# Will this change to a Trainium2 kernel pass its check?

The kernel runs 3 model parts in a row (vith, stable3, phimoe) on the 8 cores of one Trainium2 chip. It is written with Tile and Bass and kept as a source tree under src/, which a build step joins into one file. The check builds it, runs it in the instruction-level simulator with the race detector on, and compares the outputs with a reference. The source before the change passes.

## The change

~~~diff
--- a/src/common/consts.py
+++ b/src/common/consts.py
@@ -8,7 +8,7 @@
     "sel": (1024, (128, 2, 32), BF, 0, 7),
     "cols": (1152, (128, 117), BF, 0, 7),
     "colf": (1408, (128, 117), F32, 0, 7),
-    "eps": (1888, (128, 1), F32, 0, 7),
+    "eps": (1888, (128, 2), F32, 0, 7),
     "st": (1920, (128, 3, 4, 6), F32, 0, 7),
     "mv": (2208, (128, 3, 8), F32, 0, 7),
     "rcp": (2304, (128, 2, 8), F32, 0, 7),
@@ -26,7 +26,8 @@
     pool.memset(t.qk[:], 1.0).then_inc(s.cst, 1)
     pool.affine_select(t.upper[:], t.zero[:], pattern=[[-1, 128]], compare_op=OP.is_ge, fill=1.0, base=0, channel_multiplier=1)
     pool.memset(t.one_all[:], 1.0).then_inc(s.cst, 1)
-    dve.memset(t.eps[:], EPS)
+    dve.memset(t.eps[:, 0:1], EPS)
+    dve.memset(t.eps[:, 1:2], -0.5)
     dve.memset(t.one_row[:], 1.0)
     dve.memset(t.sel[:], 0.0)
     dve.memset(t.v[:, :, :, 80:81], 1.0).then_inc(s.cst_d, 1)
--- a/src/common/norm.py
+++ b/src/common/norm.py
@@ -1,49 +1,22 @@
-from concourse import mybir
-from src.common.types import EPS, FN, OP
-I32, GUESS, STEPS = mybir.dt.int32, 0x5F3759DF, 13
+from src.common.types import EPS, OP
 def part(k, n, x, rows, width, quarters):
     w = width // 4
     for i in quarters:
         op = k.dve.bn_stats(k.t.st[rows, n % 3, i, :], x[:, i * w : (i + 1) * w])
     return op
-def spread(k, n, r, rows, last):
-    s, dve, act = k.s, k.dve, k.act
+def root(k, n, rows, last):
+    s, dve = k.s, k.dve
     st, mv = k.t.st[rows, n % 3], k.t.mv[rows, n % 3]
     last.then_inc(s.n_st, 1)
     dve.wait_ge(s.n_st, n + 1)
     dve.bn_aggr(mv[:, 0:2], st[:]).then_inc(s.n_ag, 1)
-    act.wait_ge(s.n_ag, r + 1)
-    act.activation(mv[:, 2:3], mv[:, 1:2], FN.Sqrt, bias=k.t.eps[rows]).then_inc(s.n_sd, 1)
-def center(k, n, r, x, rows, out):
-    s, dve = k.s, k.dve
+    k.pool.wait_ge(s.n_ag, n + 1)
+    mv = k.t.mv[:, n % 3]
+    k.pool.tensor_tensor(mv[:, 3:4], mv[:, 1:2], k.t.eps[:, 0:1], OP.add).then_inc(s.n_sd, 1)
+    k.pool.wait_ge(s.n_sd, n + 1)
+    k.pool.tensor_tensor(mv[:, 2:3], mv[:, 3:4], k.t.eps[:, 1:2], OP.pow).then_inc(s.n_rs, 1)
+def center(k, n, x, rows, out):
     mv = k.t.mv[rows, n % 3]
-    dve.wait_ge(s.n_sd, r + 1)
-    dve.reciprocal(mv[:, 3:4], mv[:, 2:3]).then_inc(s.n_rs, 1)
-    dve.wait_ge(s.n_rs, r + 1)
-    dve.tensor_scalar(out, x, mv[:, 0:1], mv[:, 3:4], OP.subtract, OP.mult).then_inc(s.n_xn, 1)
-def newton(k, n, m, rows, last):
-    s, dve = k.s, k.dve
-    st, mv = k.t.st[rows, n % 3], k.t.mv[rows, n % 3]
-    var, v, y, t = (mv[:, i : i + 1] for i in range(1, 5))
-    done = m * STEPS
-    last.then_inc(s.n_st, 1)
-    dve.wait_ge(s.n_st, n + 1)
-    dve.bn_aggr(mv[:, 0:2], st[:]).then_inc(s.nw, 1)
-    dve.wait_ge(s.nw, done + 1)
-    dve.tensor_scalar(v, var, EPS, None, OP.add).then_inc(s.nw, 1)
-    dve.wait_ge(s.nw, done + 2)
-    dve.tensor_scalar(t.bitcast(I32), v.bitcast(I32), 1, None, OP.logical_shift_right).then_inc(s.nw, 1)
-    dve.wait_ge(s.nw, done + 3)
-    dve.tensor_scalar(y.bitcast(I32), t.bitcast(I32), -1.0, float(GUESS), OP.mult, OP.add).then_inc(s.nw, 1)
-    for i in range(3):
-        dve.wait_ge(s.nw, done + 4 + 3 * i)
-        dve.scalar_tensor_tensor(t, y, y, v, OP.mult, OP.mult).then_inc(s.nw, 1)
-        dve.wait_ge(s.nw, done + 5 + 3 * i)
-        dve.tensor_scalar(t, t, -0.5, 1.5, OP.mult, OP.add).then_inc(s.nw, 1)
-        dve.wait_ge(s.nw, done + 6 + 3 * i)
-        dve.tensor_tensor(y, y, t, OP.mult).then_inc(s.nw, 1)
-def apply(k, n, m, x, rows, out):
-    mv = k.t.mv[rows, n % 3]
-    k.dve.wait_ge(k.s.nw, (m + 1) * STEPS)
-    k.dve.tensor_scalar(out, x, mv[:, 0:1], mv[:, 3:4], OP.subtract, OP.mult).then_inc(k.s.n_xn, 1)
+    k.dve.wait_ge(k.s.n_rs, n + 1)
+    k.dve.tensor_scalar(out, x, mv[:, 0:1], mv[:, 2:3], OP.subtract, OP.mult).then_inc(k.s.n_xn, 1)
 
--- a/src/common/sems.py
+++ b/src/common/sems.py
@@ -3,7 +3,7 @@
     "d_full", "d_free",
     "cst", "cst_d",
     "colf", "wsc", "wsq",
-    "n_st", "n_ag", "n_sd", "n_rs", "n_xn", "nw",
+    "n_st", "n_ag", "n_sd", "n_rs", "n_xn",
     "rv",
     "cb_a", "cb_d",
     "rp",
--- a/src/common/warm.py
+++ b/src/common/warm.py
@@ -8,5 +8,5 @@
     for _ in range(count):
         k.pe.matmul(k.pd[d % 2][:, 0, :], k.t.eye[:], data, start=True, stop=True)
 def table(k, fn):
-    k.act.activation(k.t.mv[:, 0, 7:8], k.t.eps[:], fn)
+    k.act.activation(k.t.mv[:, 0, 7:8], k.t.eps[:, 0:1], fn)
 
--- a/src/phimoe/norm.py
+++ b/src/phimoe/norm.py
@@ -5,8 +5,8 @@
     k.dve.wait_ge(k.s.a_free, after_a)
     return norm.part(k, n, k.t.y1[ROWS, :2048], ROWS, 2048, [c])
 def send(k, n, last):
-    norm.newton(k, n, 1, ROWS, last)
-    norm.apply(k, n, 1, k.t.y1[ROWS, :2048], ROWS, k.t.h[ROWS, :])
+    norm.root(k, n, ROWS, last)
+    norm.center(k, n, k.t.y1[ROWS, :2048], ROWS, k.t.h[ROWS, :])
     k.pool.wait_ge(k.s.n_xn, n + 1)
     push(k, k.t.hall[:], k.t.h[ROWS, :], k.s.r_h, k.s.t_h, repeat="R (i p) n -> S (R p) i n", sizes={"i": 2})
 
--- a/src/vith/embed.py
+++ b/src/vith/embed.py
@@ -5,9 +5,10 @@
 def stats(k, t):
     n = N[f"x{t}"]
     k.dve.wait_ge(k.s.ld[n % 16], 16 * (n // 16 + 1))
-    norm.spread(k, t, t, ROWS, norm.part(k, t, k.t.xs[:, t], ROWS, 1280, range(4)))
-def center(k, t):
-    norm.center(k, t, t, k.t.xs[:, t], ROWS, k.t.xn[:, t % 2])
+    norm.root(k, t, ROWS, norm.part(k, t, k.t.xs[:, t], ROWS, 1280, range(4)))
+def center(k, t, after_a):
+    k.dve.wait_ge(k.s.a_full, after_a)
+    norm.center(k, t, k.t.xs[:, t], ROWS, k.t.xn[:, t % 2])
 def flip_tile(k, t, a):
     s, pe, act = k.s, k.pe, k.act
     pe.wait_ge(s.n_xn, t + 1)
--- a/src/vith/finish.py
+++ b/src/vith/finish.py
@@ -24,13 +24,8 @@
     rows = slice(32 * u, 32 * u + 32)
     k.dve.wait_ge(k.s.d_free, after_d)
     x, out = k.t.y0[rows, :], k.t.n1[rows, :]
-    last = norm.part(k, n, x, rows, 1280, range(4))
-    if g == 0:
-        norm.newton(k, n, 0, rows, last)
-        norm.apply(k, n, 0, x, rows, out)
-    else:
-        norm.spread(k, n, n - 1, rows, last)
-        norm.center(k, n, n - 1, x, rows, out)
+    norm.root(k, n, rows, norm.part(k, n, x, rows, 1280, range(4)))
+    norm.center(k, n, x, rows, out)
 def flip_group(k, n, g, d):
     s, T, u = k.s, k.t, GROUPS[g]
     rows = slice(32 * u, 32 * u + 32)
--- a/src/vith/norm2.py
+++ b/src/vith/norm2.py
@@ -10,8 +10,8 @@
     k.dve.wait_ge(k.s.d_free, after_d)
     return norm.part(k, n, k.t.x1[:], ROWS, 1280, range(2 * c, 2 * c + 2))
 def rows(k, n, last):
-    norm.spread(k, n, n, ROWS, last)
-    norm.center(k, n, n, k.t.x1[:], ROWS, k.t.h2[:])
+    norm.root(k, n, ROWS, last)
+    norm.center(k, n, k.t.x1[:], ROWS, k.t.h2[:])
 def add_bias(k, n):
     s, T, pool = k.s, k.t, k.pool
     pool.wait_ge(s.ld[N["b_down"] % 16], 16 * (N["b_down"] // 16 + 1))
--- a/src/vith/order.py
+++ b/src/vith/order.py
@@ -22,19 +22,18 @@
     for t in range(2):
         embed.stats(k, t)
     for t in range(2):
-        embed.center(k, t)
+        embed.center(k, t, 0)
     prep.to_float(k, 0, 20, N["b_a"], 1)
     prep.scale_weights(k, k.dve, "kv", range(6), k.s.wsc)
     prep.scale_weights(k, k.act, "kv", range(6, 10), k.s.wsc)
     exchange.hello(k)
-    out_proj.add_bias(k)
     a = d = 0
     flipped, held = [], []
     for t in range(TILES):
         a = embed.flip_tile(k, t, a)
         flipped.append(a)
         if 0 < t < 5:
-            embed.center(k, t + 1)
+            embed.center(k, t + 1, flipped[t - 1])
         if t == 4:
             prep.scale_weights(k, k.dve, "q", range(10), k.s.wsq)
         if t in (0, 4):
@@ -48,6 +47,7 @@
             embed.stats(k, t + 2)
         if t >= 2:
             a = qkv.columns(k, "kv", t - 2, a, held[t - 2])
+    out_proj.add_bias(k)
     a = qkv.project(k, "kv", 5, a, flipped[5])
     held.append(a)
     a = qkv.columns(k, "kv", 4, a, held[4])
~~~

## Review

The diff moves the root of the norm onto pool and shifts out_proj.add_bias in src/vith/order.py. What order do the engines' instructions take in that file, and which calls still pass the norm helpers?

~~~text
$ cat -n src/vith/order.py | sed -n '1,80p'
1	from src.common import consts, exchange, warm
2	from src.common.stream import N
3	from src.common.types import FN
4	from src.phimoe import load as phimoe_load
5	from src.phimoe import route
6	from src.stable3 import load as stable3_load
7	from src.stable3 import qkv as qkv3
8	from src.stable3 import weights
9	from src.vith import attend, embed, finish, load, mlp, norm2, out_proj, prep, qkv
10	from src.vith.config import GROUPS, HID, TILES
11	def front(k):
12	    load.first(k)
13	    load.second(k)
14	    stable3_load.small(k)
15	    phimoe_load.early(k)
16	    load.output(k)
17	    stable3_load.early(k)
18	    load.third(k)
19	    consts.make(k)
20	    warm.start(k, 80)
21	    consts.make_sel(k)
22	    for t in range(2):
23	        embed.stats(k, t)
24	    for t in range(2):
25	        embed.center(k, t)
26	    prep.to_float(k, 0, 20, N["b_a"], 1)
27	    prep.scale_weights(k, k.dve, "kv", range(6), k.s.wsc)
28	    prep.scale_weights(k, k.act, "kv", range(6, 10), k.s.wsc)
29	    exchange.hello(k)
30	    out_proj.add_bias(k)
31	    a = d = 0
32	    flipped, held = [], []
33	    for t in range(TILES):
34	        a = embed.flip_tile(k, t, a)
35	        flipped.append(a)
36	        if 0 < t < 5:
37	            embed.center(k, t + 1)
38	        if t == 4:
39	            prep.scale_weights(k, k.dve, "q", range(10), k.s.wsq)
40	        if t in (0, 4):
41	            part = "q" if t else "kv"
42	            d = prep.bias_row(k, part, d)
43	            prep.bias_row_out(k, part, d - 1)
44	        if t >= 1:
45	            a = qkv.project(k, "kv", t - 1, a, flipped[t - 1])
46	            held.append(a)
47	        if t + 2 < 6:
48	            embed.stats(k, t + 2)
49	        if t >= 2:
50	            a = qkv.columns(k, "kv", t - 2, a, held[t - 2])
51	    a = qkv.project(k, "kv", 5, a, flipped[5])
52	    held.append(a)
53	    a = qkv.columns(k, "kv", 4, a, held[4])
54	    a = qkv.project(k, "q", 0, a, 0)
55	    a = qkv.columns(k, "kv", 5, a, held[5])
56	    return a, d
57	MAXIMA = {1: [(0, 0)], 2: [(0, 1)], 3: [(0, 2), (1, 0)], 4: [(0, 3), (1, 1)], 5: [(0, 4)]}
58	def attention(k, a, d):
59	    cols = []
60	    for t in range(TILES):
61	        rows = a if t else a - 1
62	        if t < 5:
63	            a = qkv.project(k, "q", t + 1, a, 0)
64	        a = qkv.columns(k, "q", t, a, rows)
65	        cols.append(a)
66	        for h, i in MAXIMA.get(t, []):
67	            d = attend.row_max(k, h, i, d, cols[t - 1])
68	        if t == 4:
69	            d = attend.lift_half(k, 0, 0, d, d - 1)
70	    warm.table(k, FN.Exp)
71	    d = attend.row_max(k, 0, 5, d, a)
72	    d = attend.row_max(k, 1, 2, d, a)
73	    first = d = attend.lift_half(k, 0, 1, d, d - 1)
74	    d = attend.row_max(k, 1, 3, d, a)
75	    prep.to_float(k, 20, 45, N["b_down"], 2)
76	    prep.to_float(k, 45, 117, N["b_p"], 3)
77	    for j in range(3):
78	        a = attend.weights(k, 0, j, a, first)
79	        if j < 2:
80	            d = attend.row_max(k, 1, 4 + j, d, a - 1)
~~~

Lines 23 to 50 of src/vith/order.py show stats(0), stats(1), then centers, with stats(t+2) after center(t+1). From the names in the diff: who else uses eps, mv, n_sd, n_rs, n_ag, nw, the spread, center, newton and apply helpers, or the rebuilt numbering over all of src?

~~~text
$ grep -rnE '\beps\b|\bmv\b|n_sd|n_rs|n_ag|\bnw\b|norm\.|n_st|n_xn|embed\.(center|stats)|newton|spread|warm\.table|add_bias' src
src/stable3/order.py:39:        warm.table(k, FN.Exp)
src/stable3/order.py:82:                last = phimoe_norm.quarter(k, 9, c, a)
src/stable3/order.py:85:        phimoe_norm.send(k, 9, last)
src/common/norm.py:7:        op = k.dve.bn_stats(k.t.st[rows, n % 3, i, :], x[:, i * w : (i + 1) * w])
src/common/norm.py:9:def spread(k, n, r, rows, last):
src/common/norm.py:11:    st, mv = k.t.st[rows, n % 3], k.t.mv[rows, n % 3]
src/common/norm.py:12:    last.then_inc(s.n_st, 1)
src/common/norm.py:13:    dve.wait_ge(s.n_st, n + 1)
src/common/norm.py:14:    dve.bn_aggr(mv[:, 0:2], st[:]).then_inc(s.n_ag, 1)
src/common/norm.py:15:    act.wait_ge(s.n_ag, r + 1)
src/common/norm.py:16:    act.activation(mv[:, 2:3], mv[:, 1:2], FN.Sqrt, bias=k.t.eps[rows]).then_inc(s.n_sd, 1)
src/common/norm.py:19:    mv = k.t.mv[rows, n % 3]
src/common/norm.py:20:    dve.wait_ge(s.n_sd, r + 1)
src/common/norm.py:21:    dve.reciprocal(mv[:, 3:4], mv[:, 2:3]).then_inc(s.n_rs, 1)
src/common/norm.py:22:    dve.wait_ge(s.n_rs, r + 1)
src/common/norm.py:23:    dve.tensor_scalar(out, x, mv[:, 0:1], mv[:, 3:4], OP.subtract, OP.mult).then_inc(s.n_xn, 1)
src/common/norm.py:24:def newton(k, n, m, rows, last):
src/common/norm.py:26:    st, mv = k.t.st[rows, n % 3], k.t.mv[rows, n % 3]
src/common/norm.py:27:    var, v, y, t = (mv[:, i : i + 1] for i in range(1, 5))
src/common/norm.py:29:    last.then_inc(s.n_st, 1)
src/common/norm.py:30:    dve.wait_ge(s.n_st, n + 1)
src/common/norm.py:31:    dve.bn_aggr(mv[:, 0:2], st[:]).then_inc(s.nw, 1)
src/common/norm.py:32:    dve.wait_ge(s.nw, done + 1)
src/common/norm.py:33:    dve.tensor_scalar(v, var, EPS, None, OP.add).then_inc(s.nw, 1)
src/common/norm.py:34:    dve.wait_ge(s.nw, done + 2)
src/common/norm.py:35:    dve.tensor_scalar(t.bitcast(I32), v.bitcast(I32), 1, None, OP.logical_shift_right).then_inc(s.nw, 1)
src/common/norm.py:36:    dve.wait_ge(s.nw, done + 3)
src/common/norm.py:37:    dve.tensor_scalar(y.bitcast(I32), t.bitcast(I32), -1.0, float(GUESS), OP.mult, OP.add).then_inc(s.nw, 1)
src/common/norm.py:39:        dve.wait_ge(s.nw, done + 4 + 3 * i)
src/common/norm.py:40:        dve.scalar_tensor_tensor(t, y, y, v, OP.mult, OP.mult).then_inc(s.nw, 1)
src/common/norm.py:41:        dve.wait_ge(s.nw, done + 5 + 3 * i)
src/common/norm.py:42:        dve.tensor_scalar(t, t, -0.5, 1.5, OP.mult, OP.add).then_inc(s.nw, 1)
src/common/norm.py:43:        dve.wait_ge(s.nw, done + 6 + 3 * i)
src/common/norm.py:44:        dve.tensor_tensor(y, y, t, OP.mult).then_inc(s.nw, 1)
src/common/norm.py:46:    mv = k.t.mv[rows, n % 3]
src/common/norm.py:47:    k.dve.wait_ge(k.s.nw, (m + 1) * STEPS)
src/common/norm.py:48:    k.dve.tensor_scalar(out, x, mv[:, 0:1], mv[:, 3:4], OP.subtract, OP.mult).then_inc(k.s.n_xn, 1)
src/common/warm.py:11:    k.act.activation(k.t.mv[:, 0, 7:8], k.t.eps[:], fn)
src/common/sections.py:3:        "eye low lowT one_row sel cols colf eps st mv rcp upper one_all zero b_qkv row_qkv hT xn w_raw w_qkv xs qk v "
src/common/sections.py:8:        "eye low lowT one_row sel eps st mv rcp x1 part inbox y0 n1 nT row3 cs sn angles w3 alln hn w_o3 P3a P3b part3 y1 "
(73 lines in all)
~~~

The grep listed the matching lines of src/common/norm.py and was cut at 40 of 73 lines, so the list of callers is incomplete. The changed root works over mv[:, n % 3], all partitions. Which row ranges do the vith tiles use in src/vith/config.py, imported at line 10 of order.py?

~~~text
$ cat -n src/vith/config.py | sed -n '1,30p'
1	KT, TILES = 10, 6
2	HID = 5
3	GROUPS = (1, 2, 0)
~~~

config.py holds GROUPS but no row range. The diff moves eps to two columns at 1888 and changes consts.make: where do colf, eps, st and mv lie, which engine fills which tile, and is mv initialised?

~~~text
$ cat -n src/common/consts.py | sed -n '1,60p'
1	from src.common.types import AX, BF, EPS, F32, NEG, OP
2	COLS = {"g_a": (0, 10), "b_a": (10, 10), "g_m": (20, 10), "b_m": (30, 10), "b_up": (40, 5), "g_s": (45, 20), "b_s": (65, 20), "g_p": (85, 16), "b_p": (101, 16)}
3	TENSORS = {
4	    "eye": (0, (128, 128), BF, 0, 7),
5	    "low": (256, (128, 128), BF, 0, 7),
6	    "lowT": (512, (128, 128), BF, 0, 7),
7	    "one_row": (768, (1, 128), BF, 0, 7),
8	    "sel": (1024, (128, 2, 32), BF, 0, 7),
9	    "cols": (1152, (128, 117), BF, 0, 7),
10	    "colf": (1408, (128, 117), F32, 0, 7),
11	    "eps": (1888, (128, 1), F32, 0, 7),
12	    "st": (1920, (128, 3, 4, 6), F32, 0, 7),
13	    "mv": (2208, (128, 3, 8), F32, 0, 7),
14	    "rcp": (2304, (128, 2, 8), F32, 0, 7),
15	    "upper": (7840, (128, 128), BF, 0, 7),
16	    "one_all": (8096, (128, 128), BF, 0, 7),
17	    "zero": (8384, (128, 128), F32, 0, 0),
18	}
19	def make(k):
20	    t, s, dve, pool = k.t, k.s, k.dve, k.pool
21	    pool.memset(t.zero[:], 0.0).then_inc(s.cst, 1)
22	    pool.wait_ge(s.cst, 1)
23	    pool.affine_select(t.eye[:], t.zero[:], pattern=[[-1, 128]], compare_op=OP.not_equal, fill=1.0, base=0, channel_multiplier=1).then_inc(s.cst, 1)
24	    pool.affine_select(t.low[:], t.zero[:], pattern=[[-1, 128]], compare_op=OP.is_ge, fill=NEG, base=0, channel_multiplier=1)
25	    pool.affine_select(t.lowT[:], t.zero[:], pattern=[[1, 128]], compare_op=OP.is_ge, fill=NEG, base=0, channel_multiplier=-1)
26	    pool.memset(t.qk[:], 1.0).then_inc(s.cst, 1)
27	    pool.affine_select(t.upper[:], t.zero[:], pattern=[[-1, 128]], compare_op=OP.is_ge, fill=1.0, base=0, channel_multiplier=1)
28	    pool.memset(t.one_all[:], 1.0).then_inc(s.cst, 1)
29	    dve.memset(t.eps[:], EPS)
30	    dve.memset(t.one_row[:], 1.0)
31	    dve.memset(t.sel[:], 0.0)
32	    dve.memset(t.v[:, :, :, 80:81], 1.0).then_inc(s.cst_d, 1)
33	def make_sel(k):
34	    t, s, dve = k.t, k.s, k.dve
35	    dve.wait_ge(s.cst, 2)
36	    dve.wait_ge(s.cst_d, 1)
37	    with k.nc.allow_low_precision("sums of 0 and 1"):
38	        for i in range(2):
39	            op = dve.tensor_reduce(t.sel[:, i, i * 16 : i * 16 + 16], t.eye[:].rearrange("p (r q) -> p q r", q=16), AX.X, OP.add)
40	    op.then_inc(s.cst_d, 1)
41	def col(k, name, j, rows=slice(0, 128)):
42	    return k.t.colf[rows, COLS[name][0] + j : COLS[name][0] + j + 1]
~~~

config.py line 3 gives GROUPS = (1, 2, 0) but no row range. consts.py lines 10 to 13 place colf at 1408 (468 bytes, end 1876), eps at 1888, st at 1920; make writes no mv. Which calls and row ranges use the norm outside src/common?

~~~text
$ grep -rnE 'ROWS =|import .*ROWS|finish\.|norm2\.|out_proj\.add_bias|norm\.(part|spread|center|newton|apply)|s\.n_(xn|sd|rs|ag|st)|GROUPS' src
src/stable3/order.py:62:        d = vith_finish.flip_group(k, 8, 1, d)
src/stable3/order.py:65:        vith_finish.send_rows(k, y0, 1, 2)
src/stable3/order.py:67:    vith_finish.norm_group(k, 8, 1, 0)
src/stable3/order.py:74:    vith_finish.send_rows(k, y0, 0, 1)
src/stable3/order.py:80:            a = finish.fold_first(k, h, a)
src/stable3/order.py:84:        finish.give_credit(k, a)
src/stable3/order.py:88:    finish.send_first(k, y1, *rows)
src/common/norm.py:12:    last.then_inc(s.n_st, 1)
src/common/norm.py:13:    dve.wait_ge(s.n_st, n + 1)
src/common/norm.py:14:    dve.bn_aggr(mv[:, 0:2], st[:]).then_inc(s.n_ag, 1)
src/common/norm.py:15:    act.wait_ge(s.n_ag, r + 1)
src/common/norm.py:16:    act.activation(mv[:, 2:3], mv[:, 1:2], FN.Sqrt, bias=k.t.eps[rows]).then_inc(s.n_sd, 1)
src/common/norm.py:20:    dve.wait_ge(s.n_sd, r + 1)
src/common/norm.py:21:    dve.reciprocal(mv[:, 3:4], mv[:, 2:3]).then_inc(s.n_rs, 1)
src/common/norm.py:22:    dve.wait_ge(s.n_rs, r + 1)
src/common/norm.py:23:    dve.tensor_scalar(out, x, mv[:, 0:1], mv[:, 3:4], OP.subtract, OP.mult).then_inc(s.n_xn, 1)
src/common/norm.py:29:    last.then_inc(s.n_st, 1)
src/common/norm.py:30:    dve.wait_ge(s.n_st, n + 1)
src/common/norm.py:48:    k.dve.tensor_scalar(out, x, mv[:, 0:1], mv[:, 3:4], OP.subtract, OP.mult).then_inc(k.s.n_xn, 1)
src/vith/config.py:3:GROUPS = (1, 2, 0)
src/vith/norm2.py:7:from src.vith.config import GROUPS
src/vith/norm2.py:8:ROWS = slice(0, 96)
src/vith/norm2.py:11:    return norm.part(k, n, k.t.x1[:], ROWS, 1280, range(2 * c, 2 * c + 2))
src/vith/norm2.py:13:    norm.spread(k, n, n, ROWS, last)
src/vith/norm2.py:14:    norm.center(k, n, n, k.t.x1[:], ROWS, k.t.h2[:])
src/vith/norm2.py:18:    pool.wait_ge(s.n_xn, n + 1)
src/vith/norm2.py:22:    pe.wait_ge(s.n_xn, n + 1)
src/vith/norm2.py:44:    for u, recv in zip(GROUPS, ((s.r_h20, s.r_h21), (s.r_h22, s.r_h22), (s.r_h23, s.r_h23))):
src/vith/order.py:10:from src.vith.config import GROUPS, HID, TILES
src/vith/order.py:30:    out_proj.add_bias(k)
src/vith/order.py:107:        last = norm2.half(k, 6, c, d)
src/vith/order.py:108:    norm2.rows(k, 6, last)
src/vith/order.py:109:    norm2.add_bias(k, 6)
src/vith/order.py:111:    a, d = norm2.columns(k, 6, a, d)
src/vith/order.py:112:    norm2.send(k, a, d)
src/vith/order.py:118:    d = finish.fold_group(k, g, d)
src/vith/order.py:119:    finish.give_credit(k, g, d)
src/vith/order.py:122:    for g, u in enumerate(GROUPS):
src/vith/order.py:127:                    d = finish.flip_group(k, 7, 0, d)
src/vith/order.py:145:                    finish.norm_group(k, 7, 0, d)
(68 lines in all)
~~~

The caller list above was cut at 40 of 68 lines. The diff rewrites the norm of a group in src/vith/finish.py, with rows 32 * u to 32 * u + 31. Which semaphores order the groups, and which norm numbers and flip waits do they take?

~~~text
$ cat -n src/vith/finish.py | sed -n '1,60p'
1	from src.common import norm
2	from src.common.exchange import GAIN, credit, push
3	from src.common.flip import blocks, flip
4	from src.common.fold import fold
5	from src.vith.config import GROUPS
6	def fold_group(k, g, d):
7	    s, T = k.s, k.t
8	    u = GROUPS[g]
9	    rows = slice(32 * u, 32 * u + 32)
10	    k.pe.wait_ge(s.cst_d, 2)
11	    k.dve.wait_ge(s.xo, 2)
12	    add, out = (lambda c, x=x: x[rows, 320 * c : 320 * c + 320] for x in (T.x1, T.y0))
13	    return fold(k, d, T.inbox[:, 1 - g % 2], 0, 320, (s.r_in0, s.r_in1)[g % 2], 2 * GAIN * (g // 2 + 1), add, out)
14	def give_credit(k, g, after_d):
15	    k.pool.wait_ge(k.s.d_free, after_d)
16	    if g == 0:
17	        credit(k, k.s.cr0)
18	def send_rows(k, y0, u, groups):
19	    dst = y0[256 * u : 256 * (u + groups), :].rearrange("(i r p) n -> i r p n", r=8, p=16)
20	    src = k.t.y0[32 * u : 32 * (u + groups), :]
21	    push(k, dst, src, (k.s.r_y00, k.s.r_y01)[u > 0], k.s.t_y, repeat="R (i p) n -> S i R p n", sizes={"i": 2 * groups})
22	def norm_group(k, n, g, after_d):
23	    u = GROUPS[g]
24	    rows = slice(32 * u, 32 * u + 32)
25	    k.dve.wait_ge(k.s.d_free, after_d)
26	    x, out = k.t.y0[rows, :], k.t.n1[rows, :]
27	    last = norm.part(k, n, x, rows, 1280, range(4))
28	    if g == 0:
29	        norm.newton(k, n, 0, rows, last)
30	        norm.apply(k, n, 0, x, rows, out)
31	    else:
32	        norm.spread(k, n, n - 1, rows, last)
33	        norm.center(k, n, n - 1, x, rows, out)
34	def flip_group(k, n, g, d):
35	    s, T, u = k.s, k.t, GROUPS[g]
36	    rows = slice(32 * u, 32 * u + 32)
37	    out = blocks(k.pd[d % 2], 10, 32)
38	    k.pe.wait_ge(s.n_xn, n + 1)
39	    k.pe.wait_ge(s.d_free, max(d - 1, 0))
40	    flip(k, out, T.n1[:], rows, range(10), 10).then_inc(s.d_full, 1)
41	    k.dve.wait_ge(s.d_full, d + 1)
42	    k.dve.tensor_copy(T.nT[:, g], out).then_inc(s.d_free, 1)
43	    k.pool.wait_ge(s.d_free, d + 1)
44	    push(k, T.alln[:, g], T.nT[:, g], (s.r_n1, s.r_n2)[g], s.t_n, repeat="R p j n -> S p R j n")
45	    return d + 1
~~~

The grep showed norm calls 6 (rows 0 to 95), 7 and 8, while its list was cut again. Line 145 of src/vith/order.py makes norm 7 (group index 0), whose root would go to pool. What stands ahead of and behind it on pool, and on act or DVE?

~~~text
$ cat -n src/vith/order.py | sed -n '80,156p'
80	            d = attend.row_max(k, 1, 4 + j, d, a - 1)
81	    d = attend.lift_half(k, 1, 0, d, d - 1)
82	    a = attend.weights(k, 0, 3, a, first)
83	    second = d = attend.lift_half(k, 1, 1, d, d - 1)
84	    for j in range(4, 6):
85	        a = attend.weights(k, 0, j, a, first)
86	    held = a
87	    for j in range(6):
88	        a = attend.weights(k, 1, j, a, second)
89	        if j < 3:
90	            d = attend.values(k, 0, (2 * j, 2 * j + 1), d, held)
91	        elif j == 3:
92	            d = attend.values(k, 1, (0, 1, 2), d, a - 1)
93	        else:
94	            d = attend.values(k, 1, (j - 1,), d, a - 1)
95	    d = attend.values(k, 1, (5,), d, a)
96	    return a, d
97	def owner(k, a, d):
98	    out_proj.send_mix(k, d)
99	    for j in range(2):
100	        weights.combine(k, j)
101	    a, d = out_proj.flip_mix(k, a, d)
102	    after = a, d
103	    for j in range(2, 7):
104	        weights.combine(k, j)
105	    for c in range(2):
106	        d = out_proj.project(k, c, d, *after)
107	        last = norm2.half(k, 6, c, d)
108	    norm2.rows(k, 6, last)
109	    norm2.add_bias(k, 6)
110	    d = weights.bias_part(k, 0, d)
111	    a, d = norm2.columns(k, 6, a, d)
112	    norm2.send(k, a, d)
113	    warm.table(k, FN.Gelu_apprx_tanh)
114	    d = weights.bias_part(k, 1, d)
115	    phimoe_load.middle(k, d)
116	    return a, d
117	def fold(k, g, d):
118	    d = finish.fold_group(k, g, d)
119	    finish.give_credit(k, g, d)
120	    return d
121	def mlp_groups(k, a, d):
122	    for g, u in enumerate(GROUPS):
123	        for tiles in (range(0, 1), range(1, 2)) if g == 0 else (range(0, 2),):
124	            for f in range(HID):
125	                a = mlp.up(k, g, u, f, a, tiles)
126	                if g == 2 and f == 2:
127	                    d = finish.flip_group(k, 7, 0, d)
128	        if g == 0:
129	            for j in range(7, 10):
130	                weights.combine(k, j)
131	        after = a
132	        if g == 2:
133	            stable3_load.late(k, a)
134	            phimoe_load.middle_b(k)
135	        if g == 1:
136	            route.choose(k, d)
137	            d = route.places(k, d)
138	        if g == 2:
139	            d = route.first_pass(k, d)
140	        for i in range(2):
141	            a, d = mlp.down(k, g, i, a, d, after)
142	            if g and i == 0:
143	                d = fold(k, g - 1, d)
144	                if g == 1:
145	                    finish.norm_group(k, 7, 0, d)
146	            if g < 2:
147	                mlp.send(k, g, i, a, d)
148	    qkv3.order_tokens(k, 0)
149	    return a, d
~~~

Line 145 of src/vith/order.py makes norm 7 behind fold(k, g - 1, d), in the pass g == 1. The grep put norm_group(k, 8, 1, 0) at src/stable3/order.py line 67, between two send_rows, and norm 9 at line 85. Which pool work surrounds them and what does it wait for?

~~~text
$ cat -n src/stable3/order.py | sed -n '22,90p'
22	    return a
23	def pair(k, t, a, d, early, late, last):
24	    u = t + 1
25	    a = qkv.project(k, "qk", t, a)
26	    rows = a
27	    a = qkv.project(k, "v", t, a)
28	    qkv.rotate(k, t, rows)
29	    a, d = early(a, d)
30	    qkv.project(k, "qk", u, a + 1, range(5))
31	    cols = qkv.columns(k, t, a)
32	    a = rows = qkv.project(k, "qk", u, a + 1, range(5, 10))
33	    d = scores(k, t, a, d, cols)
34	    a = qkv.project(k, "v", u, a)
35	    if t == 2:
36	        phimoe_load.late(k, a)
37	    qkv.rotate(k, u, rows)
38	    if t == 0:
39	        warm.table(k, FN.Exp)
40	        k.pe.wait_ge(k.s.t_p0, 2 * SENT)
41	    d = lifted = attend.lift_tile(k, t, d)
42	    a = weighed = weights(k, t, a, lifted)
43	    a = cols = qkv.columns(k, u, a)
44	    d = mixed = attend.values(k, t, d, weighed)
45	    a, d = late(a, d)
46	    d = scores(k, u, a, d, cols)
47	    a = flipped = out_proj.flip_mix(k, t, a, mixed)
48	    a, d = out_half(k, t, 0, a, d, flipped)
49	    d = lifted = attend.lift_tile(k, u, d)
50	    a = weighed = weights(k, u, a, lifted)
51	    a, d = out_half(k, t, 1, a, d, flipped)
52	    if t == 0:
53	        qkv.order_tokens(k, 1)
54	    d = mixed = attend.values(k, u, d, weighed)
55	    a, d = last(a, d)
56	    a = flipped = out_proj.flip_mix(k, u, a, mixed)
57	    for h in range(2):
58	        a, d = out_half(k, u, h, a, d, flipped)
59	    return a, d
60	def first(k, a, d, y0):
61	    def early(a, d):
62	        d = vith_finish.flip_group(k, 8, 1, d)
63	        for i in range(2):
64	            mlp.send(k, 2, i, 0, 0)
65	        vith_finish.send_rows(k, y0, 1, 2)
66	        return a, d
67	    vith_finish.norm_group(k, 8, 1, 0)
68	    qkv.prepare(k)
69	    def last(a, d):
70	        d = fold(k, 2, d)
71	        phimoe_load.late_b(k, d)
72	        return a, d
73	    a, d = pair(k, 0, a, d, early, lambda a, d: (a, d), last)
74	    vith_finish.send_rows(k, y0, 0, 1)
75	    return a, d
76	def second(k, a, d, y1):
77	    rows = []
78	    def late(a, d):
79	        for h in range(2):
80	            a = finish.fold_first(k, h, a)
81	            for c in range(2 * h, 2 * h + 2):
82	                last = phimoe_norm.quarter(k, 9, c, a)
83	        rows.append(a)
84	        finish.give_credit(k, a)
85	        phimoe_norm.send(k, 9, last)
86	        return a, d
87	    a, d = pair(k, 2, a, d, lambda a, d: (a, d), late, lambda a, d: (a, d))
88	    finish.send_first(k, y1, *rows)
89	    return a, d
~~~

In stable3/order.py, norm_group for norm 8 (line 67) is called ahead of qkv.prepare and of pair. The diff adds a DVE wait on a_full inside embed.center, ahead of norm.center, and uses mv over all partitions. Which rows do norms 0 to 5 cover, and what guards xn[:, t % 2]?

~~~text
$ cat -n src/vith/embed.py | sed -n '1,40p'
1	from src.common import norm
2	from src.common.flip import blocks, flip
3	from src.common.stream import N
4	ROWS = slice(0, 128)
5	def stats(k, t):
6	    n = N[f"x{t}"]
7	    k.dve.wait_ge(k.s.ld[n % 16], 16 * (n // 16 + 1))
8	    norm.spread(k, t, t, ROWS, norm.part(k, t, k.t.xs[:, t], ROWS, 1280, range(4)))
9	def center(k, t):
10	    norm.center(k, t, t, k.t.xs[:, t], ROWS, k.t.xn[:, t % 2])
11	def flip_tile(k, t, a):
12	    s, pe, act = k.s, k.pe, k.act
13	    pe.wait_ge(s.n_xn, t + 1)
14	    pe.wait_ge(s.a_free, max(a - 1, 0))
15	    slot = k.pa[a % 2]
16	    for u in range(2):
17	        op = flip(k, blocks(slot[:, u : u + 1], 5, 128), k.t.xn[:, t % 2], ROWS, range(5 * u, 5 * u + 5), 10)
18	    op.then_inc(s.a_full, 1)
19	    act.wait_ge(s.a_full, a + 1)
20	    for u in range(2):
21	        op = act.copy(k.t.hT[:, 5 * u : 5 * u + 5, t * 128 : t * 128 + 128], blocks(slot[:, u : u + 1], 5, 128))
22	    op.then_inc(s.a_free, 1)
23	    return a + 1
~~~

embed.py line 4 gives rows 0 to 127, so norms 0 to 5 write mv columns 0 and 1 of all three slots for all partitions. order.py line 148 calls qkv3.order_tokens(k, 0) just ahead of norm 8. On which engine does it run, and for what does it wait?

~~~text
$ cat -n src/stable3/qkv.py | sed -n '1,60p'
1	from concourse import mybir
2	from src.common.exchange import GAIN
3	from src.common.flip import blocks
4	from src.common.stream import N
5	from src.common.types import OP
6	from src.stable3.config import HEADS, KT
7	I32, ONE = mybir.dt.int32, 0x3F80
8	def order_tokens(k, g):
9	    s, T = k.s, k.t
10	    k.pool.wait_ge((s.r_n1, s.r_n2)[g], GAIN)
11	    for t in range(2 * g, 2 * g + 2):
12	        src = T.alln[:, g, :, :, t % 2 * 16 : t % 2 * 16 + 16].rearrange("p r j q -> p j r q")
13	        k.pool.tensor_copy(T.hn[:, :, t * 128 : t * 128 + 128].rearrange("p j (r q) -> p j r q", r=8), src).then_inc(s.hn, 1)
14	def prepare(k):
15	    T, pool = k.t, k.pool
16	    pool.memset(T.v3[:, :, :, 80:81], 1.0)
17	    pool.memset(T.mix3[:, :, 320:], 0.0)
18	    for n in ("cos", "sin"):
19	        pool.wait_ge(k.s.ld[N[n] % 16], 16 * (N[n] // 16 + 1))
20	    for h in range(2):
21	        half = slice(h * 10, h * 10 + 10)
22	        pool.tensor_copy(T.cs[:, :, half], T.angles[:, 0])
23	        pool.tensor_scalar(T.sn[:, :, half], T.angles[:, 1], 2.0 * h - 1.0, None, OP.mult)
24	    pool.memset(T.qk3[:, :, :HEADS, 80:82].bitcast(I32), 0)
25	    pool.memset(T.qk3[:, :, HEADS:, 80:82].bitcast(I32), ONE)
26	    pool.memset(T.qk3[:, :, :, 82:].bitcast(I32), 0).then_inc(k.s.cst_d, 1)
27	def project(k, part, t, n, js=range(KT)):
28	    s, T, pe, act = k.s, k.t, k.pe, k.act
29	    slot, parts = k.pa[n % 2], {"qk": (0, 1), "v": (2,)}[part]
30	    if js[0] == 0:
31	        pe.wait_ge(s.hn, t + 1)
32	        pe.wait_ge(s.cb_d, 10)
33	        pe.wait_ge(s.a_free, max(n - 1, 0))
34	    for j in js:
35	        tokens = T.hn[:, j, t * 128 : t * 128 + 128]
36	        for u, x in enumerate(parts):
37	            pe.matmul(slot[:, u, :320], tokens, T.w3[:, j, x], start=j == 0, stop=False)
38	    if js[-1] < KT - 1:
39	        return n
40	    for u, x in enumerate(parts):
41	        op = pe.matmul(slot[:, u, :320], T.one_row[:], T.row3[:, :, x * 160 : x * 160 + 160], start=False, stop=True)
42	    op.then_inc(s.a_full, 1)
43	    act.wait_ge(s.cst_d, 3)
44	    act.wait_ge(s.a_full, n + 1)
45	    heads = slot[:, : len(parts), :320].rearrange("p s (h e) -> p s h e", e=80)
46	    if part == "v":
47	        act.copy(T.v3[:, t, :, :80], heads[:, 0]).then_inc(s.a_free, 1)
48	    else:
49	        act.wait_ge(s.rp, 2 * max(t - 1, 0))
50	        rot, rest = (x.rearrange("p (s h) e -> p s h e", s=2) for x in (T.rot[:, t % 2], T.qk3[:, t]))
51	        act.copy(rot, heads[:, :, :, :20])
52	        act.copy(rest[:, :, :, 20:80], heads[:, :, :, 20:]).then_inc(s.a_free, 1)
53	    return n + 1
54	def rotate(k, t, after_a):
55	    s, T, dve = k.s, k.t, k.dve
56	    cs, sn = (x[:, t, :].unsqueeze(1).to_broadcast([128, 8, 20]) for x in (T.cs, T.sn))
57	    rot, turn = T.rot[:, t % 2], T.turn
58	    dve.wait_ge(s.cst_d, 3)
59	    dve.wait_ge(s.a_free, after_a)
60	    dve.wait_ge(s.rp, 2 * t)
~~~

order_tokens (lines 9 to 13) runs on pool and waits for r_n1, so the root of norm 8 stands behind it; flip_group(7) at order.py line 127 is emitted earlier. The diff also moves out_proj.add_bias behind the loop: which loads, tiles and semaphores does it use, and who waits for it?

~~~text
$ cat -n src/vith/out_proj.py | sed -n '1,60p'
1	from src.common.exchange import GAIN, push
2	from src.common.flip import blocks, flip
3	from src.common.stream import N
4	from src.common.types import OP
5	ROWS = slice(0, 96)
6	def add_bias(k):
7	    s, T, pool = k.s, k.t, k.pool
8	    for n in ("b_o", *(f"own{i}" for i in range(6))):
9	        pool.wait_ge(s.ld[N[n] % 16], 16 * (N[n] // 16 + 1))
10	    pool.wait_ge(s.n_xn, 6)
11	    pool.wait_ge(s.wsq, 1)
12	    pool.tensor_tensor(T.xo[:], T.own[:], T.b_o[:], OP.add).then_inc(s.xo, 1)
13	def send_mix(k, after_d):
14	    k.pool.wait_ge(k.s.hello, GAIN)
15	    k.pool.wait_ge(k.s.d_free, after_d)
16	    push(k, k.t.got[:], k.t.mix[:], k.s.r_mix, k.s.t_mix, rearrange="R (S p) t c -> S (t p) R c")
17	def flip_mix(k, a, d):
18	    s, T, pe = k.s, k.t, k.pe
19	    src = T.got[:].rearrange("p r c -> p (r c)")
20	    pe.wait_ge(s.r_mix, GAIN)
21	    halves = blocks(k.pa[a % 2], 5, 96), blocks(k.pd[d % 2], 5, 96)
22	    pe.wait_ge(s.a_free, max(a - 1, 0))
23	    flip(k, halves[0], src, ROWS, range(5), 10).then_inc(s.a_full, 1)
24	    pe.wait_ge(s.d_free, max(d - 1, 0))
25	    flip(k, halves[1], src, ROWS, range(5, 10), 10).then_inc(s.d_full, 1)
26	    k.act.wait_ge(s.a_full, a + 1)
27	    k.act.copy(T.mT[:, :5], halves[0]).then_inc(s.a_free, 1)
28	    k.dve.wait_ge(s.d_full, d + 1)
29	    k.dve.tensor_copy(T.mT[:, 5:], halves[1]).then_inc(s.d_free, 1)
30	    return a + 1, d + 1
31	def project(k, c, d, after_a, after_d):
32	    s, T, pe = k.s, k.t, k.pe
33	    ps, cols = k.pd[d % 2], slice(c * 640, c * 640 + 640)
34	    pe.wait_ge(s.a_free, after_a)
35	    pe.wait_ge(s.d_free, max(d - 1, after_d))
36	    for n in ("w_o0", "w_o1"):
37	        pe.wait_ge(s.ld[N[n] % 16], 16 * (N[n] // 16 + 1))
38	    for u in range(2):
39	        lo = c * 640 + u * 320
40	        for j in range(10):
41	            op = pe.matmul(ps[ROWS, u, :320], T.mT[:, j, :], T.w_o[:, j, lo : lo + 320], start=j == 0, stop=j == 9)
42	    op.then_inc(s.d_full, 1)
43	    k.dve.wait_ge(s.xo, 1)
44	    k.dve.wait_ge(s.d_full, d + 1)
45	    x1, xo = (x[:, cols].rearrange("p (u n) -> p u n", u=2) for x in (T.x1, T.xo))
46	    k.dve.tensor_tensor(x1, ps[ROWS, :, :320], xo, OP.add).then_inc(s.d_free, 1)
47	    return d + 1
~~~

out_proj.add_bias runs on pool and waits for n_xn 6 (line 10) and wsq 1 (line 11), so placing it behind the loop keeps it after roots 2 to 5. What do the libraries say of pow in a pool tensor_tensor, the operation the changed root depends on?

~~~text
$ grep -rnE '\bpow\b|\.power\b' lib/concourse
(library or docs, not printed)
~~~

The grep answers that alu_op_type.py defines pow and numerics/gpsimd.py describes it as an operation of the pool engine, for tensor_tensor too. Norm 8 behind r_n1 closes no cycle in the order read; the tenants of the h2 and n1 memory and the row range of norm 9 stayed unread. Does the changed kernel pass the check?

## Verdict

1. The change takes 1/sqrt(var + EPS) from act (Sqrt) and DVE (reciprocal, newton) to two pool operations. The library grep describes pow on pool, so refusal is unlikely.
2. Memory: eps ends at 1888 + 8 = 1896, before st at 1920; colf ends at 1408 + 468 = 1876. Closed.
3. Unwritten rows: pool reads 128 partitions of mv. embed.py line 4 covers 0 to 127 in norms 0 to 5, filling the three slots before norms 6 to 9. Closed.
4. xn: act's n_sd ordered center after earlier flips; now center(t + 1) waits for a_full of flipped[t - 1], the last flip reading the same half. Closed.
5. add_bias waits on pool for n_xn 6 and wsq 1 (out_proj.py lines 10, 11). In its old place it would block roots 2 to 5; behind the loop it follows them. Closed.
6. The weightiest risk is deadlock: order_tokens(0) waits for r_n1 ahead of root 8. The push of norm 7 is emitted at order.py line 127, before fold(1) and line 148, and nothing read there needs norm 8. Group 2 sends and send_rows come later. No cycle was found.
7. Counts: n_ag, n_sd and n_rs each rise once per norm in order, so n + 1 fits.
8. Open: act-to-DVE ordering lost for h2 and n1 memory, pool waits in unread files, and the rows of norm 9. These likely hold, so the kernel likely passes.

Forecast: passes.

## The check

~~~text
tile_stack_vith_stable3_phimoe.py: 45 modules, 1581 lines
Relative error of output 0 in the simulator: 3.509e-03
Relative error of output 1 in the simulator: 5.019e-03
Relative error of output 2 in the simulator: 6.067e-03
1 passed
~~~

## What the pass rests on

The check passed, so the kernel does not end in any of the hazards left open. The place of out_proj.add_bias in src/vith/order.py decides whether pool can run roots 2 to 5. What happens when the call alone returns to its former place, behind exchange.hello and ahead of the loop?

The place of add_bias behind the loop keeps pool free for the roots of norms 2 to 5, which embed.stats(k, t + 2) emits inside the loop. Ahead of the loop, add_bias stops pool at its wait for n_xn 6 (src/vith/out_proj.py line 10), after the roots of norms 0 and 1. DVE center 2 then waits for n_rs 3, which the root of norm 2 behind add_bias on pool would raise. n_xn stays at 2, so both engines wait for ever and the run should deadlock on every core.

~~~diff
--- a/src/vith/order.py
+++ b/src/vith/order.py
@@ -27,6 +27,7 @@
     prep.scale_weights(k, k.dve, "kv", range(6), k.s.wsc)
     prep.scale_weights(k, k.act, "kv", range(6, 10), k.s.wsc)
     exchange.hello(k)
+    out_proj.add_bias(k)
     a = d = 0
     flipped, held = [], []
     for t in range(TILES):
@@ -47,7 +48,6 @@
             embed.stats(k, t + 2)
         if t >= 2:
             a = qkv.columns(k, "kv", t - 2, a, held[t - 2])
-    out_proj.add_bias(k)
     a = qkv.project(k, "kv", 5, a, flipped[5])
     held.append(a)
     a = qkv.columns(k, "kv", 4, a, held[4])
~~~

Deadlock of the run: pool waits in add_bias for n_xn 6 with n_xn at 2, and DVE waits in norm.center for n_rs 3 with n_rs at 2.

~~~text
tile_stack_vith_stable3_phimoe.py: 45 modules, 1581 lines
E   concourse.bass_interp.DeadlockException: Deadlock detected!
Core 4 deadlocked waiting for Sem114 (n_xn), sem=2 is_ge 3 in I-520
Core 4 deadlocked waiting for Sem113 (n_rs), sem=2 is_ge 3 in I-489
Core 4 deadlocked waiting for Sem101 (a_full), sem=3 is_ge 4 in I-532
Core 4 deadlocked waiting for Sem114 (n_xn), sem=2 is_ge 6 in I-426
Core 4 deadlocked waiting for Sem104 (d_free), sem=1 is_ge 26 in I-1404
(cores stuck: [0, 1, 2, 3, 4, 5, 6, 7]; every core's waits and its program are in check.log)
1 failed
~~~

## Why

The change moves the root of each norm to pool (src/common/norm.py), and DVE's center waits for its n_rs. In src/vith/out_proj.py, add_bias stops pool until n_xn reaches 6. With that call behind the loop in src/vith/order.py the check passed. With it alone back ahead of the loop, root 2 stood behind it on pool while center 2 needed that root, and the run deadlocked: on core 4, n_xn stood at 2 against 6 and n_rs at 2 against 3. The runs do not isolate the added a_full wait on xn or the position of root 8 behind order_tokens.

Pool's wait for n_xn 6 held ahead of the loop while centers 2 to 5 needed no root from pool, failed there once they did, and held behind the loop that emits those roots.

Read before the verdict: src/vith/order.py:1-80, src/vith/config.py:1-30, src/common/consts.py:1-60, src/vith/finish.py:1-60, src/vith/order.py:80-156, src/stable3/order.py:22-90, src/vith/embed.py:1-40, src/stable3/qkv.py:1-60, src/vith/out_proj.py:1-60.
